# Will this change to a Trainium2 kernel pass its check?

The kernel runs 3 model parts in a row (w2v, aftf, olmo1) on the 8 cores of one Trainium2 chip. It is written with Tile and Bass and kept as a source tree under src/, which a build step joins into one file. The check builds it, runs it in the instruction-level simulator with the race detector on, and compares the outputs with a reference. The source before the change passes.

## The change

~~~diff
--- a/src/common/columns.py
+++ b/src/common/columns.py
@@ -1,19 +1,23 @@
 from src.common.base import BF16, F32, P
+from src.common.stream import fetch
 class Columns:
     def __init__(self):
-        self.views, self.tiles = {}, {}
+        self.views, self.tiles, self.staged = {}, {}, {}
     def load(self, env, space, bank, group, names, queue):
-        nc = env.nc
         rows = {n: env.ins[n].shape[0] // P for n in names}
         total = sum(rows.values())
         assert total <= P, (group, total)
         turned = self.tiles[group] = env.hold.tile([P, total], F32, f"cols_{group}")
         stage = space.tile([total, P], BF16, f"rows_{group}")
-        at = 0
+        at, transfers = 0, []
         for n in names:
-            queue.dma_start(stage[at : at + rows[n], :], env.ins[n][:].rearrange("(r c) -> r c", c=P))
+            transfers.append((stage[at : at + rows[n], :], env.ins[n][:].rearrange("(r c) -> r c", c=P)))
             self.views[n] = turned[:, at : at + rows[n]]
             at += rows[n]
+        fetch(env, env.tc.alloc_semaphore(f"cols_{group}"), stage, transfers, queue)
+        self.staged[group] = (stage, turned, total, bank)
+    def turn(self, env, group):
+        nc, (stage, turned, total, bank) = env.nc, self.staged.pop(group)
         ps = env.arena.bank(bank, [P, total], BF16, f"turn_{group}")
         nc.tensor.transpose(ps[:], stage[:], env.consts.identity[:total, :total])
         nc.vector.tensor_copy(turned[:], ps[:])
--- a/src/common/mlp.py
+++ b/src/common/mlp.py
@@ -10,20 +10,24 @@
         loads.append(up[:, :, j * BLOCK : (j + 1) * BLOCK])
         loads.append(down[:, j * TILES : (j + 1) * TILES, :])
     return loads
-class GeluMlp:
+class Pass:
     LEAD = 2
-    def __init__(self, env, blocks, h, b_up, acc, ups, hids, release):
-        self.env, self.blocks, self.h, self.b_up, self.acc = env, blocks, h, b_up, acc
+    def __init__(self, env, blocks, h, b_up, acc, ups, hids, js=range(HID // BLOCK), cols=slice(None), release=True):
+        self.env, self.blocks, self.h, self.b_up, self.acc, self.cols = env, blocks, h, b_up, acc, cols
         self.ups, self.hids, self.release, self.at, self.open = ups, hids, release, 0, {}
+        self.tiles = [j * TILES + i for j in js for i in range(TILES)]
     def left(self):
-        return HID_TILES + self.LEAD - self.at
+        return len(self.tiles) + self.LEAD - self.at
     def step(self, count=1):
         for _ in range(min(count, self.left())):
-            if self.at < HID_TILES:
-                self._up(self.at)
+            if self.at < len(self.tiles):
+                self._up(self.tiles[self.at])
             if self.at >= self.LEAD:
-                self._down(self.at - self.LEAD)
+                self._down(self.tiles[self.at - self.LEAD])
             self.at += 1
+    def run(self):
+        self.step(self.left())
+        return self
     def _up(self, t):
         nc, (j, i), ps = self.env.nc, divmod(t, TILES), self.ups()
         w = self.blocks[2 * j].view
@@ -36,7 +40,8 @@
         w = self.blocks[2 * j + 1].view
         for m in range(KT):
             start = t == 0 and self.acc.opens_bank(m)
-            nc.tensor.matmul(self.acc[m], w[:, i, m * P : (m + 1) * P], hid[:], start=start, stop=t == HID_TILES - 1, skip_group_check=True)
+            out = self.acc[m][:, self.cols]
+            nc.tensor.matmul(out, w[:, i, m * P : (m + 1) * P], hid[:], start=start, stop=t == HID_TILES - 1, skip_group_check=True)
         if self.release and i == TILES - 1:
             self.blocks[2 * j].done()
             self.blocks[2 * j + 1].done()
--- a/src/common/stream.py
+++ b/src/common/stream.py
@@ -11,9 +11,14 @@
         return one
     def done(self):
         self.stream.release(self)
+def fetch(env, sem, tile, transfers, queue=None):
+    with env.tc.tile_critical(name="fetch", done={(sem, 16 * len(transfers)): [tile]}):
+        for dst, src in transfers:
+            (queue or env.nc.sync).dma_start(dst, src).then_inc(sem, 16)
 class Stream:
     def __init__(self, env, slots):
         self.env, self.slots, self.blocks, self.loaded, self.freed = env, slots, [], 0, 0
+        self.sems = [env.tc.alloc_semaphore(f"slot{i}") for i in range(SLOTS)]
     def plan(self, loads):
         new = [Block(self, src if isinstance(src, list) else [src]) for src in loads]
         self.blocks += new
@@ -25,8 +30,8 @@
             for src in block.srcs:
                 _, k, n = src.shape
                 block.views.append(slot[:, at : at + k * n].rearrange("p (k n) -> p k n", k=k))
-                self.env.nc.sync.dma_start(block.views[-1], src)
                 at += k * n
+            fetch(self.env, self.sems[self.loaded % SLOTS], slot, list(zip(block.views, block.srcs)))
             self.loaded += 1
     def release(self, block):
         block.over = True
--- /dev/null
+++ b/src/common/warm.py
@@ -0,0 +1,8 @@
+from src.common.base import BANK, F32, P
+def warm(env, bank, us):
+    mean = env.consts.mean[:]
+    moving = mean.unsqueeze(1).broadcast_to([P, BANK // P, P])
+    ps = env.arena.bank(bank, [P, BANK], F32, "warm_ps")
+    for _ in range(round(us / 0.265)):
+        env.nc.tensor.matmul(ps[:].rearrange("p (t c) -> p t c", c=P), mean, moving, start=True, stop=True)
+
--- a/src/schedule.py
+++ b/src/schedule.py
@@ -12,10 +12,11 @@
 from src.common.env import Env
 from src.common.exchange import session
 from src.common.lands import FirstLands, LastLands
-from src.common.mlp import GeluMlp
+from src.common.mlp import Pass
 from src.common.project import Accumulators
 from src.common.rows import to_rows
 from src.common.stream import SLOT, Stream
+from src.common.warm import warm
 from src.olmo1 import config as olmo1_config
 from src.olmo1 import entry, finish, glu
 from src.olmo1 import loads as olmo1_loads
@@ -23,13 +24,13 @@
 from src.w2v import loads as w2v_loads
 from src.w2v import output, own
 from src.w2v.attend import attend
-from src.w2v.config import NEXT, OWN, REST
+from src.w2v.config import FULL, NEXT, OWN, REST
 def run(tc, ins, outs):
     with ExitStack() as st:
         env = Env(tc, tc.nc, ins, outs)
         env.arena = Arena(st, tc)
         env.hold = env.arena.space("hold")
-        st.enter_context(tc.manual_schedule(engines={ENG.PE}))
+        st.enter_context(tc.manual_schedule(engines={ENG.PE, ENG.SP}))
         env.consts, env.cols = Consts(env), Columns()
         env.stream = Stream(env, env.arena.space("ring").turns(SLOTS, [P, SLOT], BF16, "slot"))
         plan = env.stream.plan
@@ -48,34 +49,43 @@
     nc, arena = env.nc, env.arena
     w2v, aftf, _ = weights
     side = arena.space("lands", skip=12 * 1024)
-    side_rows = env.hold
+    rows, held = env.hold, {}
     def first_columns():
-        env.cols.load(env, side_rows, 5, "w2v_first", w2v_config.FIRST_VECTORS, nc.scalar)
-    attend(env, first_columns, w2v, lands.mix)
-    env.cols.load(env, side_rows, 6, "w2v", w2v_config.VECTORS, nc.gpsimd)
-    env.cols.load(env, side_rows, 7, "rest", aftf_config.VECTORS + olmo1_config.VECTORS, nc.gpsimd)
-    near = Near(env, side)
+        env.cols.load(env, rows, 5, "w2v_first", w2v_config.FIRST_VECTORS, nc.scalar)
+    def more_loads():
+        env.cols.load(env, rows, 6, "w2v", w2v_config.VECTORS, nc.sync)
+        env.cols.load(env, rows, 7, "rest", aftf_config.VECTORS + olmo1_config.VECTORS, nc.sync)
+        held["near"] = Near(env, side)
+        held["rows"] = own.load_rows(env, side)
+    attend(env, first_columns, more_loads, w2v, lands.mix)
+    env.cols.turn(env, "w2v")
+    env.cols.turn(env, "rest")
+    near = held["near"]
     near.exponentials()
+    warm(env, 4, 2.5)
     near.turn()
     tail = arena.space("work")
     z = tail.tile([P, KT, OWN], F32, "w2v_z")
     h2 = tail.tile([P, KT, OWN], BF16, "w2v_h2")
     y = env.hold.tile([P, KT, OWN], BF16, "y0")
-    hids = [tail.turns(4, [P, c.stop - c.start], BF16, f"w2v_hid{i}") for i, c in enumerate((NEXT, REST))]
+    every = slice(0, OWN)
+    hids = {c.stop: tail.turns(4, [P, c.stop - c.start], BF16, f"w2v_hid{c.start}_{c.stop}") for c in (NEXT, REST)}
     scratch = tail.over()
     zb = scratch.tile([P, KT, OWN], BF16, "w2v_zb")
-    res = own.residual(env, scratch)
+    res = own.residual(env, scratch, *held["rows"])
+    warm(env, 4, 2.5)
     own.out_project(env, w2v.w_o, lands.mix, res, z, zb)
+    wide_hids = scratch.turns(4, [P, OWN], BF16, "w2v_hid")
     own.norm(env, scratch, z, zb, h2)
-    def mlp(cols, banks, hid, release):
-        n = cols.stop - cols.start
-        ups = arena.banks((0, 1, 2), [P, n], F32, "w2v_up_ps")
-        acc = Accumulators(env, banks, n, f"w2v_acc{n}_")
-        return GeluMlp(env, w2v.mlp, h2[:, :, cols], env.cols["w2v_b_up"], acc, ups, hid, release), acc
-    first, first_acc = mlp(NEXT, (6,), hids[0], False)
-    rest, rest_acc = mlp(REST, (5, 7), hids[1], True)
-    first.step(first.left())
-    output.add_up(env, first_acc, z, y, NEXT)
+    acc = Accumulators(env, (5, 6, 7), OWN, "w2v_acc")
+    def mlp(js, cols, hid, release):
+        ups = arena.banks((0, 1, 2), [P, cols.stop - cols.start], F32, "w2v_up_ps")
+        return Pass(env, w2v.mlp, h2[:, :, cols], env.cols["w2v_b_up"], acc, ups, hid, js, cols, release)
+    mlp(range(0, FULL), every, wide_hids, True).run()
+    own.add_bias(env, z)
+    mlp(range(FULL, 8), NEXT, hids[NEXT.stop], False).run()
+    rest = mlp(range(FULL, 8), REST, hids[REST.stop], True)
+    output.add_up(env, acc, z, y, NEXT)
     rows = tail.over()
     x = y[:, :, NEXT]
     a = tail.over()
@@ -86,7 +96,7 @@
     norm.mean()
     norm.variance(load, then=tables.GELU)
     aftf_own.gather_norm(env, norm, h, lands.h1)
-    rest.step(12)
+    rest.step(10)
     b = a.over()
     f = Features(env, b, aftf, lands.h1, near.turned)
     f.keys()
@@ -97,22 +107,23 @@
     rest.step(2)
     f.mix(mix[:])
     env.links.scatter([(lands.mix1[:], mix[:])], "R p (S a) -> S p R a")
-    rest.step(rest.left())
-    output.add_up(env, rest_acc, z, y, REST)
+    rest.run()
+    output.add_up(env, acc, z, y, REST)
     c = a.over()
     o = aftf_own.Own(env, c, x, aftf.w_o, lands.mix1)
     o.project()
     o.second_norm()
     acc = Accumulators(env, (6,), 64, "aftf_acc")
+    every = slice(0, 64)
     hid = c.turns(4, [P, 64], BF16, "aftf_hid")
     ups = arena.banks((0, 1, 2), [P, 64], F32, "aftf_up_ps")
-    m = GeluMlp(env, aftf.mlp, o.h, env.cols["aftf_b_mup"], acc, ups, hid, True)
+    m = Pass(env, aftf.mlp, o.h, env.cols["aftf_b_mup"], acc, ups, hid)
     m.step(4)
     rows = c.over()
     env.links.gather(output.send_next(env, rows, y, lands.y0) + output.send_rest(env, rows, y, lands.y0), "R t d -> S (R t) d")
-    m.step(m.left())
+    m.run()
     y1 = env.hold.tile([P, KT, 64], BF16, "y1")
-    output.add_up(env, acc, o.z, y1, slice(0, 64))
+    output.add_up(env, acc, o.z, y1, every)
     env.nc.scalar.dma_start(env.outs[0][:, :], lands.y0)
     return y1, rows
 def last_layer(env, weights, lands, y1, tail):
--- a/src/w2v/attend.py
+++ b/src/w2v/attend.py
@@ -1,6 +1,6 @@
 from src.common import tables
-from src.common.base import BF16, P
-from src.w2v.config import HEAD_ROWS, TAIL, TOKENS
+from src.common.base import BF16, CORES, P
+from src.w2v.config import OWN
 from src.w2v.entry import Entry
 from src.w2v.maxima import Maxima
 from src.w2v.mixing import Mixing
@@ -20,17 +20,20 @@
     *(("E", 1, 0, 3), ("E", 1, 0, 4), ("E", 1, 1, 0), ("S", 1, 0), ("E", 1, 1, 1), ("F", 1, 0), ("S", 1, 1), ("E", 1, 1, 2), ("F", 1, 1)),
     *(("E", 1, 1, 3), ("E", 1, 1, 4), ("S", 1, 2), ("S", 1, 3), ("F", 1, 2), ("S", 1, 4), ("F", 1, 3), ("F", 1, 4)),
 ]
-def attend(env, first_columns, weights, own):
+def attend(env, first_columns, more_loads, weights, own):
     tables.switch(env, tables.LOGEXP)
     work, ring = env.arena.space("work"), env.arena.space("ring", skip=env.arena.base_of_slot(8))
     entry = Entry(env, ring)
-    entry.load()
+    first_columns()
+    entry.load(0, 2)
+    env.stream.fill(1)
+    entry.load(2, 5)
     env.stream.fill(8)
-    first_columns()
+    env.cols.turn(env, "w2v_first")
     heads = Heads(env, work)
     proj = Projection(env, ring, weights.qkv, entry.h, heads)
     proj.fold()
-    mix = work.tile([P, TOKENS], BF16, "mix")
+    mix = work.tile([P, CORES, OWN], BF16, "mix")
     maxima = Maxima(env, work, heads)
     mixing = Mixing(env, work, heads, proj.bias[:, 2:3], mix)
     def step(*names):
@@ -51,13 +54,12 @@
     for name in PROJECT:
         step(name)
     weights.qkv.done()
+    more_loads()
     env.stream.fill(16)
     for name in MIX_FIRST:
         step(name)
     mixing.more_banks()
     for name in MIX_SECOND:
         step(name)
-    pattern = "R p (S a) -> S p R a"
-    pairs = [(own[:, :, TAIL:], mix[:, 0:HEAD_ROWS]), (own[:, :, 0:TAIL], mix[:, HEAD_ROWS:TOKENS])]
-    env.links.scatter(pairs, pattern)
+    env.links.scatter([(own[:], mix[:])], "R p S a -> S p R a")
 
--- a/src/w2v/config.py
+++ b/src/w2v/config.py
@@ -15,6 +15,7 @@
 REST = slice(0, TAIL + EVEN)
 NEXT = slice(TAIL + EVEN, OWN)
 HEAD_ROWS = 1024
+FULL = 4
 FIRST_VECTORS = ["w2v_g_a", "w2v_b_a", "w2v_b_q", "w2v_b_k", "w2v_b_v"]
 VECTORS = ["w2v_b_o", "w2v_g_m", "w2v_b_m", "w2v_b_up", "w2v_b_down"]
 
--- a/src/w2v/entry.py
+++ b/src/w2v/entry.py
@@ -1,5 +1,6 @@
 from src.common.base import ALU, BF16, D, KT, P
 from src.common.norm import RowStats
+from src.common.stream import fetch
 from src.w2v.config import EPS, TILES, TOKENS
 ON_POOL = (4, 6, 8)
 class Entry:
@@ -10,10 +11,10 @@
         self.h = space.tile([P, KT, TOKENS], BF16, "h_all")
         self.stats, self.columns = RowStats(env, space, 2, 3), {}
         self.turned = env.arena.banks((0, 1), [P, KT, P], BF16, "turned")
-    def load(self):
+    def load(self, first, last):
         x = self.env.ins["w2v_x"][:, :].rearrange("(i t p) d -> i p t d", p=P, t=2)
-        for i, tile in enumerate(self.x):
-            self.env.nc.sync.dma_start(tile[:], x[i])
+        for i, tile in list(enumerate(self.x))[first:last]:
+            fetch(self.env, self.env.tc.alloc_semaphore(f"x_rows{i}"), tile, [(tile[:], x[i])])
     def turn(self, t):
         nc, x = self.env.nc, self.x[t // 2][:, t % 2, :]
         if t % 2 == 0:
--- a/src/w2v/mixing.py
+++ b/src/w2v/mixing.py
@@ -1,5 +1,5 @@
-from src.common.base import ACT, ALU, BANK, BF16, F32, P
-from src.w2v.config import CHUNKS, E, HEAD_ROWS, HEADS, SCALE, SEG, SEG_TILES, SEGS
+from src.common.base import ACT, ALU, BANK, BF16, CORES, F32, P
+from src.w2v.config import CHUNKS, E, HEADS, SCALE, SEG, SEG_TILES, SEGS, TAIL
 class Mixing:
     def __init__(self, env, space, heads, bias, mix):
         self.env, self.heads, self.bias, self.mix = env, heads, bias, mix
@@ -35,10 +35,13 @@
     def turn(self, s, i):
         nc, rows, tp = self.env.nc, self.open.pop((s, i)), self.turn_ps()
         nc.tensor.transpose(tp[:], rows[:].rearrange("p h e -> p (h e)"), self.env.consts.identity[:])
-        col = s * SEG + i * P
-        dst, src = self.mix[:, col : col + P], tp[:]
-        if col < HEAD_ROWS:
-            dst = dst.rearrange("p (two t) -> p two t", two=2)
-            src = src.rearrange("p (t two) -> p two t", two=2)
+        t = s * SEG_TILES + i
+        if t < CORES:
+            dst = self.mix[:, t, TAIL:].rearrange("p (two t) -> p two t", two=2)
+            src = tp[:].rearrange("p (t two) -> p two t", two=2)
+        else:
+            first = (t - CORES) * (P // TAIL)
+            dst = self.mix[:, first : first + P // TAIL, 0:TAIL]
+            src = tp[:].rearrange("p (o t) -> p o t", t=TAIL)
         nc.scalar.activation(dst, src, ACT.Identity, bias=self.bias)
 
--- a/src/w2v/output.py
+++ b/src/w2v/output.py
@@ -2,7 +2,7 @@
 from src.common.rows import to_rows
 from src.w2v.config import HEAD_ROWS, NEXT, REST, TAIL
 def add_up(env, acc, z, y, cols):
-    acc.drain(lambda ps, m: env.nc.vector.tensor_tensor(y[:, m, cols], ps, z[:, m, cols], ALU.add))
+    acc.drain(lambda ps, m: env.nc.vector.tensor_tensor(y[:, m, cols], ps[:, :, cols], z[:, m, cols], ALU.add))
 def _heads(land, parity):
     return land[0:HEAD_ROWS, :].rearrange("(r two) d -> two r d", two=2)[parity]
 def send_next(env, space, y, land):
--- a/src/w2v/own.py
+++ b/src/w2v/own.py
@@ -5,15 +5,16 @@
 from src.common.project import Accumulators, project
 from src.common.rows import from_rows
 from src.w2v.config import EPS, EVEN, HEAD_ROWS, ODD, OWN, TAIL
-def residual(env, space):
-    nc, b = env.nc, env.cols["w2v_b_o"]
+def load_rows(env, space):
+    pid, x, n = env.nc.sync.partition_id(), env.ins["w2v_x"], EVEN + ODD
+    rows = space.tile([n, D], BF16, "own_rows")
+    env.nc.sync.dma_start(rows[:], x[bass.ds(pid * n, n), :])
+    tail = space.tile([TAIL, D], BF16, "own_tail_rows")
+    env.nc.sync.dma_start(tail[:], x[bass.ds(pid * TAIL + HEAD_ROWS, TAIL), :])
+    return rows, tail
+def residual(env, space, rows, tail):
+    nc, b, n = env.nc, env.cols["w2v_b_o"], EVEN + ODD
     out = space.tile([P, KT, OWN], F32, "w2v_res")
-    pid, x = nc.sync.partition_id(), env.ins["w2v_x"]
-    n = EVEN + ODD
-    rows = space.tile([n, D], BF16, "own_rows")
-    nc.sync.dma_start(rows[:], x[bass.ds(pid * n, n), :])
-    tail = space.tile([TAIL, D], BF16, "own_tail_rows")
-    nc.sync.dma_start(tail[:], x[bass.ds(pid * TAIL + HEAD_ROWS, TAIL), :])
     ps = from_rows(env, 6, tail, TAIL, "own_tail")
     nc.vector.tensor_tensor(out[:, :, 0:TAIL], ps[:], b.unsqueeze(2).broadcast_to([P, KT, TAIL]), ALU.add)
     ps = from_rows(env, 7, rows, n, "own")
@@ -30,11 +31,12 @@
     acc.drain(add)
     for block in w_o:
         block.done()
+def add_bias(env, z):
+    bias = env.cols["w2v_b_down"]
+    env.nc.gpsimd.tensor_tensor(z[:], z[:], bias.unsqueeze(2).broadcast_to([P, KT, OWN]), ALU.add)
 def norm(env, space, z, zb, out):
     fn = FeatureNorm(env, space, 3, z[:], zb, EPS, "w2v_fn", env.cols["w2v_g_m"], env.cols["w2v_b_m"])
     fn.mean()
     fn.variance(then=tables.GELU)
     fn.finish(out)
-    bias = env.cols["w2v_b_down"]
-    env.nc.gpsimd.tensor_tensor(z[:], z[:], bias.unsqueeze(2).broadcast_to([P, KT, OWN]), ALU.add)
 
~~~

## Review

The change adds ENG.SP to the manual schedule, moves loads into tile_critical fetches with semaphores, and merges two MLP accumulators. In what order does src/schedule.py create spaces and issue loads, and which engines stand in the manual schedule before the change?

~~~text
$ cat -n src/schedule.py | sed -n '1,80p'
1	from contextlib import ExitStack
2	from src.aftf import config as aftf_config
3	from src.aftf import loads as aftf_loads
4	from src.aftf import own as aftf_own
5	from src.aftf.features import Features
6	from src.aftf.near import Near
7	from src.common import tables
8	from src.common.arena import SLOTS, Arena
9	from src.common.base import BF16, ENG, F32, KT, P
10	from src.common.columns import Columns
11	from src.common.consts import Consts
12	from src.common.env import Env
13	from src.common.exchange import session
14	from src.common.lands import FirstLands, LastLands
15	from src.common.mlp import GeluMlp
16	from src.common.project import Accumulators
17	from src.common.rows import to_rows
18	from src.common.stream import SLOT, Stream
19	from src.olmo1 import config as olmo1_config
20	from src.olmo1 import entry, finish, glu
21	from src.olmo1 import loads as olmo1_loads
22	from src.w2v import config as w2v_config
23	from src.w2v import loads as w2v_loads
24	from src.w2v import output, own
25	from src.w2v.attend import attend
26	from src.w2v.config import NEXT, OWN, REST
27	def run(tc, ins, outs):
28	    with ExitStack() as st:
29	        env = Env(tc, tc.nc, ins, outs)
30	        env.arena = Arena(st, tc)
31	        env.hold = env.arena.space("hold")
32	        st.enter_context(tc.manual_schedule(engines={ENG.PE}))
33	        env.consts, env.cols = Consts(env), Columns()
34	        env.stream = Stream(env, env.arena.space("ring").turns(SLOTS, [P, SLOT], BF16, "slot"))
35	        plan = env.stream.plan
36	        weights = (
37	            w2v_loads.Weights(plan(w2v_loads.loads(ins))),
38	            aftf_loads.Weights(plan(aftf_loads.loads(ins))),
39	            olmo1_loads.Weights(plan(olmo1_loads.loads(ins))),
40	        )
41	        lands = FirstLands(env)
42	        with session(env, lands, 4):
43	            y1, tail = first_layers(env, weights, lands)
44	        lands = LastLands(env)
45	        with session(env, lands, 6):
46	            last_layer(env, weights[2], lands, y1, tail)
47	def first_layers(env, weights, lands):
48	    nc, arena = env.nc, env.arena
49	    w2v, aftf, _ = weights
50	    side = arena.space("lands", skip=12 * 1024)
51	    side_rows = env.hold
52	    def first_columns():
53	        env.cols.load(env, side_rows, 5, "w2v_first", w2v_config.FIRST_VECTORS, nc.scalar)
54	    attend(env, first_columns, w2v, lands.mix)
55	    env.cols.load(env, side_rows, 6, "w2v", w2v_config.VECTORS, nc.gpsimd)
56	    env.cols.load(env, side_rows, 7, "rest", aftf_config.VECTORS + olmo1_config.VECTORS, nc.gpsimd)
57	    near = Near(env, side)
58	    near.exponentials()
59	    near.turn()
60	    tail = arena.space("work")
61	    z = tail.tile([P, KT, OWN], F32, "w2v_z")
62	    h2 = tail.tile([P, KT, OWN], BF16, "w2v_h2")
63	    y = env.hold.tile([P, KT, OWN], BF16, "y0")
64	    hids = [tail.turns(4, [P, c.stop - c.start], BF16, f"w2v_hid{i}") for i, c in enumerate((NEXT, REST))]
65	    scratch = tail.over()
66	    zb = scratch.tile([P, KT, OWN], BF16, "w2v_zb")
67	    res = own.residual(env, scratch)
68	    own.out_project(env, w2v.w_o, lands.mix, res, z, zb)
69	    own.norm(env, scratch, z, zb, h2)
70	    def mlp(cols, banks, hid, release):
71	        n = cols.stop - cols.start
72	        ups = arena.banks((0, 1, 2), [P, n], F32, "w2v_up_ps")
73	        acc = Accumulators(env, banks, n, f"w2v_acc{n}_")
74	        return GeluMlp(env, w2v.mlp, h2[:, :, cols], env.cols["w2v_b_up"], acc, ups, hid, release), acc
75	    first, first_acc = mlp(NEXT, (6,), hids[0], False)
76	    rest, rest_acc = mlp(REST, (5, 7), hids[1], True)
77	    first.step(first.left())
78	    output.add_up(env, first_acc, z, y, NEXT)
79	    rows = tail.over()
80	    x = y[:, :, NEXT]
~~~

src/schedule.py line 32 put PE alone in the manual schedule. What do the remaining lines of src/schedule.py scatter and place after the first MLP?

~~~text
$ cat -n src/schedule.py | sed -n '79,133p'
79	    rows = tail.over()
80	    x = y[:, :, NEXT]
81	    a = tail.over()
82	    norm = aftf_own.first_norm(env, a, x)
83	    h = a.tile([P, KT, 64], BF16, "aftf_h")
84	    mix = a.tile([P, aftf_config.TOKENS], BF16, "aftf_mix")
85	    load = tables.switch(env, tables.LOGEXP)
86	    norm.mean()
87	    norm.variance(load, then=tables.GELU)
88	    aftf_own.gather_norm(env, norm, h, lands.h1)
89	    rest.step(12)
90	    b = a.over()
91	    f = Features(env, b, aftf, lands.h1, near.turned)
92	    f.keys()
93	    f.values()
94	    f.gates()
95	    rest.step(2)
96	    f.turns()
97	    rest.step(2)
98	    f.mix(mix[:])
99	    env.links.scatter([(lands.mix1[:], mix[:])], "R p (S a) -> S p R a")
100	    rest.step(rest.left())
101	    output.add_up(env, rest_acc, z, y, REST)
102	    c = a.over()
103	    o = aftf_own.Own(env, c, x, aftf.w_o, lands.mix1)
104	    o.project()
105	    o.second_norm()
106	    acc = Accumulators(env, (6,), 64, "aftf_acc")
107	    hid = c.turns(4, [P, 64], BF16, "aftf_hid")
108	    ups = arena.banks((0, 1, 2), [P, 64], F32, "aftf_up_ps")
109	    m = GeluMlp(env, aftf.mlp, o.h, env.cols["aftf_b_mup"], acc, ups, hid, True)
110	    m.step(4)
111	    rows = c.over()
112	    env.links.gather(output.send_next(env, rows, y, lands.y0) + output.send_rest(env, rows, y, lands.y0), "R t d -> S (R t) d")
113	    m.step(m.left())
114	    y1 = env.hold.tile([P, KT, 64], BF16, "y1")
115	    output.add_up(env, acc, o.z, y1, slice(0, 64))
116	    env.nc.scalar.dma_start(env.outs[0][:, :], lands.y0)
117	    return y1, rows
118	def last_layer(env, weights, lands, y1, tail):
119	    space = env.arena.space("work")
120	    entry.norm_gather(env, space, y1, lands.unit)
121	    rows = to_rows(env, tail, 4, y1[:], 64, "y1")
122	    env.links.gather([(lands.y1, rows[:])], "R t d -> S (R t) d")
123	    h = entry.apply_gain(env, space, lands.unit)
124	    res = finish.residual(env, space, lands.y1)
125	    hid = glu.hidden(env, space, weights.glu, h)
126	    env.nc.scalar.dma_start(env.outs[1][:, :], lands.y1)
127	    parts = [space.tile([P, olmo1_config.WIDTH], BF16, f"part{t}") for t in range(2)]
128	    for t in range(2):
129	        glu.down_product(env, weights.down, hid, parts[t], t)
130	        finish.send_share(env, lands, parts[t], t)
131	    for t in range(2):
132	        finish.add_shares(env, space, lands, res, t)
133	        finish.store(env, lands, t)
~~~

src/schedule.py lines 79 to 116 showed that rest.step runs between AFTF stages, with one scatter to lands.mix1 (line 99) ahead of its last steps (line 100) and one gather into lands.y0 (line 112) after them. The new fetch fills the ring slots under tile_critical with a semaphore and a count in done. Which docs pages describe done and manual_schedule?

~~~text
$ grep -rnE 'done=|done=\{|manual_schedule' docs
(library or docs, not printed)
~~~

In docs/trainium-docs/programming-models/02-tile.md, line 147 says that values count from the section's entry and that sections can share a semaphore. Which conditions around that must a DMA fetch body meet, and what does the manual schedule do to waits?

~~~text
$ cat -n docs/trainium-docs/programming-models/02-tile.md | sed -n '116,195p'
(library or docs, not printed)
~~~

Line 147 of 02-tile.md says done values count from the section's entry, and line 184 that inside the manual region each engine listed for it issues in written order; so the counts of a shared slot semaphore start anew per section. Open hazards: PSUM banks 5 to 7 held longer, side rows in zone lands, SP order. Which zones do src/common/lands.py lands occupy?

~~~text
$ cat -n src/common/lands.py | sed -n '1,19p'
1	from src.common.base import BF16, CORES, D, KT, P
2	class FirstLands:
3	    def __init__(self, env):
4	        nc, space = env.nc, env.arena.space("lands")
5	        self.mix = space.tile([P, CORES, 160], BF16, "land_mix")
6	        self.h1 = space.tile([P, CORES, KT, 64], BF16, "land_h1")
7	        self.mix1 = space.tile([P, CORES, 64], BF16, "land_mix1")
8	        self.y0 = nc.dram_tensor("land_y0", [1280, D], BF16)[:, :]
9	    def all(self):
10	        return [self.mix[:], self.h1[:], self.mix1[:], self.y0]
11	class LastLands:
12	    def __init__(self, env):
13	        nc, space = env.nc, env.arena.space("lands")
14	        self.unit = space.tile([P, CORES, KT, 64], BF16, "land_unit")
15	        self.share = [space.tile([P, CORES, 256], BF16, f"land_share{t}") for t in range(2)]
16	        self.y2 = [space.tile([P, CORES, 256], BF16, f"land_y2_{t}") for t in range(2)]
17	        self.y1 = nc.dram_tensor("land_y1", [512, D], BF16)[:, :]
18	    def all(self):
19	        return [self.unit[:], *(t[:] for t in self.share), *(t[:] for t in self.y2), self.y1]
~~~

src/common/lands.py lines 4 to 7 put the SBUF landing tiles at the start of zone lands, the first a [P, CORES, 160] mix tile; the side space begins 12 KiB into the same zone. What are the sizes D, KT, TILES and HID that decide offsets and step counts?

~~~text
$ grep -rnE '^[A-Z_, ]+ = ' src
src/olmo1/config.py:2:TOKENS = 256
src/olmo1/config.py:3:ROW_TILES = TOKENS // P
src/olmo1/config.py:4:WIDTH = 2048
src/olmo1/config.py:6:HID = 1024
src/olmo1/config.py:7:HID_TILES = HID // P
src/olmo1/config.py:8:OWN = 64
src/olmo1/config.py:9:SENDERS = TOKENS // OWN
src/olmo1/config.py:10:EPS = 1e-6
src/olmo1/config.py:11:OUT = 256
src/olmo1/config.py:12:VECTORS = ["olmo1_g_m"]
src/olmo1/loads.py:4:PAIR = 2 * P
src/common/norm.py:22:    HALVES = (slice(0, KT // 2), slice(KT // 2, KT))
src/common/base.py:3:P = 128
src/common/base.py:4:CORES = 8
src/common/base.py:5:D = 1024
src/common/base.py:6:KT = D // P
src/common/base.py:9:ACT = mybir.ActivationFunctionType
src/common/base.py:10:ALU = mybir.AluOpType
src/common/base.py:11:AX = mybir.AxisListType
src/common/base.py:12:ENG = mybir.EngineType
src/common/base.py:13:PSUM = bass.MemoryType.PSUM
src/common/base.py:14:ALL = [list(range(CORES))]
src/common/base.py:15:BANK = 512
src/common/base.py:16:KIB = 1024
src/common/arena.py:4:SLOT_BYTES = 8 * KIB
src/common/arena.py:5:SLOTS = 16
src/common/arena.py:6:ZONES = dict(hold=11 * KIB, lands=24 * KIB + 512, work=44 * KIB, ring=SLOTS * SLOT_BYTES)
src/common/arena.py:7:LIMIT = 207 * KIB + 768
src/common/arena.py:8:ALIGN = 32
src/common/arena.py:9:BANK_BYTES = 2 * KIB
src/common/stream.py:3:SLOT = 4096
src/common/tables.py:2:LOGEXP = "natural_log_exp_and_others"
src/common/tables.py:3:GELU = "gelu_apprx_tanh_and_others"
src/common/tables.py:4:SILU = "silu_and_others"
src/common/tables.py:5:ORDER = mybir.DependencyInfo(mybir.DependencyClass.NoSync, mybir.DependencyReason.DATA)
src/common/mlp.py:3:HID = 4096
src/common/mlp.py:4:BLOCK = 512
src/common/mlp.py:5:TILES = BLOCK // P
src/common/mlp.py:6:HID_TILES = HID // P
src/common/mlp.py:14:    LEAD = 2
(77 lines in all)
~~~

src/common/base.py lines 5 and 6 give D 1024 and KT 8, so lands take 2560 + 8192 + 1024 = 11776 bytes, below the side offset of 12288. How does Accumulators in src/common/project.py divide banks and when does opens_bank hold?

~~~text
$ cat -n src/common/project.py | sed -n '1,19p'
1	from src.common.base import BANK, F32, KT, P
2	class Accumulators:
3	    def __init__(self, env, numbers, n, name):
4	        self.n, self.per = n, BANK // n
5	        assert len(numbers) * self.per >= KT
6	        self.held = [env.arena.bank(b, [P, self.per, n], F32, f"{name}{i}") for i, b in enumerate(numbers)]
7	    def __getitem__(self, m):
8	        return self.held[m // self.per][:, m % self.per, :]
9	    def opens_bank(self, m):
10	        return m % self.per == 0
11	    def drain(self, fn):
12	        for i, bank in enumerate(self.held):
13	            m = slice(i * self.per, min((i + 1) * self.per, KT))
14	            if m.start < KT:
15	                fn(bank[:, : m.stop - m.start, :], m)
16	def project(env, acc, weights, act):
17	    for m in range(KT):
18	        for k in range(KT):
19	            env.nc.tensor.matmul(acc[m], weights(k)[:, m * P : (m + 1) * P], act(k), start=k == 0, stop=k == KT - 1)
~~~

src/common/project.py line 4 gives 512 // 160 = 3 column groups per bank, so the new accumulator fills banks 5, 6 and 7 with 3, 3 and 2 groups. Which bank numbers does Features pass while the accumulator in 5 to 7 is live?

~~~text
$ cat -n src/aftf/features.py | sed -n '1,53p'
1	from src.common.base import ACT, ALU, AX, BF16, F32, KT, P
2	from src.aftf.config import TILES, TOKENS
3	class Features:
4	    def __init__(self, env, space, weights, h, near_t):
5	        self.env, self.weights, self.h, self.near_t = env, weights, h, near_t
6	        flat = [P, TOKENS]
7	        self.heavy, self.held = space.tile(flat, BF16, "heavy"), space.tile(flat, BF16, "heavy_v")
8	        self.gate, self.gated, self.inv = (space.tile(flat, F32, n) for n in ("gate", "gated", "den_inv"))
9	        self.rows = {n: space.tile([P, TILES, P], BF16, f"{n}_rows") for n in ("num", "den")}
10	        self.columns = {n: space.tile([P, 1], F32, n) for n in ("k_top", "k_shift", "half_bq")}
11	    def _project(self, j, bank):
12	        ps = self.env.arena.bank(bank, [P, TOKENS], F32, f"aftf_proj{j}")
13	        for k in range(KT):
14	            self.env.nc.tensor.matmul(ps[:], self.weights.kvq.views[j][:, k, :], self.h[:, :, k, :], start=k == 0, stop=k == KT - 1)
15	        return ps
16	    def keys(self):
17	        nc, b, ps = self.env.nc, self.env.cols["aftf_b_k"][:, 0:1], self._project(0, 3)
18	        top, shift = self.columns["k_top"], self.columns["k_shift"]
19	        nc.vector.tensor_reduce(top[:], ps[:], axis=AX.X, op=ALU.max)
20	        nc.vector.tensor_tensor(top[:], top[:], b, ALU.add)
21	        nc.vector.tensor_tensor(shift[:], b, top[:], ALU.subtract)
22	        nc.scalar.activation(self.heavy[:], ps[:], ACT.Exp, bias=shift[:])
23	    def values(self):
24	        ps = self._project(1, 4)
25	        self.env.nc.vector.scalar_tensor_tensor(self.held[:], ps[:], self.env.cols["aftf_b_v"][:, 0:1], self.heavy[:], ALU.add, ALU.mult)
26	    def gates(self):
27	        nc, ps, half = self.env.nc, self._project(2, 6), self.columns["half_bq"]
28	        nc.gpsimd.tensor_scalar(half[:], self.env.cols["aftf_b_q"][:, 0:1], 0.5, None, ALU.mult)
29	        nc.scalar.activation(self.gate[:], ps[:], ACT.Tanh, bias=half[:], scale=0.5)
30	        nc.gpsimd.tensor_scalar(self.gate[:], self.gate[:], 1.0, 0.5, ALU.add, ALU.mult)
31	        self.weights.kvq.done()
32	    def _turn(self, x, name, bank):
33	        ps = self.env.arena.bank(bank, [P, TILES, P], BF16, f"{name}_turn")
34	        for t in range(TILES):
35	            self.env.nc.tensor.transpose(ps[:, t, :], x[:, t * P : (t + 1) * P], self.env.consts.identity[:])
36	        return ps
37	    def turns(self):
38	        den, num = self._turn(self.heavy, "den", 3), self._turn(self.held, "num", 4)
39	        self.env.nc.scalar.copy(self.rows["den"][:], den[:])
40	        self.env.nc.vector.tensor_copy(self.rows["num"][:], num[:])
41	    def _sum(self, name, bank):
42	        acc = self.env.arena.bank(bank, [P, TOKENS], F32, f"{name}_ps")
43	        for r in range(TILES):
44	            c = slice(r * P, TOKENS)
45	            self.env.nc.tensor.matmul(acc[:, c], self.rows[name][:, r, :], self.near_t[:, r, c], start=r == 0, stop=r == TILES - 1, skip_group_check=True)
46	        return acc
47	    def mix(self, out):
48	        nc = self.env.nc
49	        den = self._sum("den", 3)
50	        nc.vector.reciprocal(self.inv[:], den[:])
51	        num = self._sum("num", 4)
52	        nc.vector.tensor_tensor(self.gated[:], num[:], self.gate[:], ALU.mult)
53	        nc.vector.tensor_tensor(out, self.gated[:], self.inv[:], ALU.mult)
~~~

src/aftf/features.py line 27 takes bank 6 for aftf_proj2 in gates, a file the change leaves alone, while the new accumulator holds bank 6 until rest.run and add_up REST. What do docs say of a pool tile with offset= placed over a tile that is still used later?

~~~text
$ grep -rnE offset= docs/trainium-docs/programming-models/02-tile.md
(library or docs, not printed)
~~~

02-tile.md line 48: the first write to a tile placed with offset= is held back until every overlapping tile that was written before it has been used for the last time. What do lines 20 to 70 say of a tile written earlier and used again after the overlapping one?

~~~text
$ cat -n docs/trainium-docs/programming-models/02-tile.md | sed -n '20,72p'
(library or docs, not printed)
~~~

02-tile.md line 48 names no exception for later uses, so bank 6 in gates looks like a cycle. Does src/aftf/near.py leave room for the own_rows and own_tail_rows tiles of 2048 bytes each in the 12800-byte side space?

~~~text
$ cat -n src/aftf/near.py | sed -n '1,23p'
1	from src.common.base import ACT, ALU, AX, BF16, F32, P
2	from src.aftf.config import TILES, TOKENS
3	class Near:
4	    def __init__(self, env, space):
5	        self.env = env
6	        self.pos = space.tile([P, TILES, TOKENS], BF16, "pos")
7	        self.rows = space.tile([P, TILES, TOKENS], BF16, "near_rows")
8	        self.top = space.tile([P, TILES], F32, "pos_top")
9	        self.turned = env.hold.tile([P, TILES, TOKENS], BF16, "near_t")
10	        env.nc.sync.dma_start(self.pos[:], env.ins["aftf_pos"][:, :].rearrange("(t p) r -> p t r", p=P))
11	    def exponentials(self):
12	        nc, near = self.env.nc, self.rows
13	        nc.vector.tensor_reduce(self.top[:], self.pos[:], axis=AX.X, op=ALU.max, negate=True)
14	        for t in range(TILES):
15	            nc.scalar.activation(near[:, t, :], self.pos[:, t, :], ACT.Exp, bias=self.top[:, t : t + 1])
16	        pattern = [[P, TILES], [-1, TOKENS]]
17	        nc.gpsimd.affine_select(near[:], near[:], pattern=pattern, compare_op=ALU.is_ge, fill=0.0, base=0, channel_multiplier=1)
18	    def turn(self):
19	        for r in range(TILES):
20	            ps = self.env.arena.bank(4 + r % 2, [P, TILES, P], BF16, "near_turn")
21	            for t in range(r, TILES):
22	                self.env.nc.tensor.transpose(ps[:, t, :], self.rows[:, t, r * P : (r + 1) * P], self.env.consts.identity[:])
23	            self.env.nc.vector.tensor_copy(self.turned[:, r, r * P :], ps[:, r:, :].rearrange("p t c -> p (t c)"))
~~~

src/aftf/near.py lines 6 to 9 put pos, near_rows and top on the side space and near_t in hold; with 4 x 512 BF16 these are 8224 bytes, leaving 4576 for 4096 of rows. Does src/common/mlp.py run each down step over all KT accumulator groups, bank 6 included, on PE, with a start flag at t 0?

~~~text
$ cat -n src/common/mlp.py | sed -n '1,42p'
1	from src.common.base import ACT, KT, P
2	from src.common.stream import row_tiles
3	HID = 4096
4	BLOCK = 512
5	TILES = BLOCK // P
6	HID_TILES = HID // P
7	def mlp_loads(w_up, w_down):
8	    up, down, loads = row_tiles(w_up), row_tiles(w_down), []
9	    for j in range(HID // BLOCK):
10	        loads.append(up[:, :, j * BLOCK : (j + 1) * BLOCK])
11	        loads.append(down[:, j * TILES : (j + 1) * TILES, :])
12	    return loads
13	class GeluMlp:
14	    LEAD = 2
15	    def __init__(self, env, blocks, h, b_up, acc, ups, hids, release):
16	        self.env, self.blocks, self.h, self.b_up, self.acc = env, blocks, h, b_up, acc
17	        self.ups, self.hids, self.release, self.at, self.open = ups, hids, release, 0, {}
18	    def left(self):
19	        return HID_TILES + self.LEAD - self.at
20	    def step(self, count=1):
21	        for _ in range(min(count, self.left())):
22	            if self.at < HID_TILES:
23	                self._up(self.at)
24	            if self.at >= self.LEAD:
25	                self._down(self.at - self.LEAD)
26	            self.at += 1
27	    def _up(self, t):
28	        nc, (j, i), ps = self.env.nc, divmod(t, TILES), self.ups()
29	        w = self.blocks[2 * j].view
30	        for k in range(KT):
31	            nc.tensor.matmul(ps[:], w[:, k, i * P : (i + 1) * P], self.h[:, k, :], start=k == 0, stop=k == KT - 1)
32	        hid = self.open[t] = self.hids()
33	        nc.scalar.activation(hid[:], ps[:], ACT.Gelu_apprx_tanh, bias=self.b_up[:, t : t + 1])
34	    def _down(self, t):
35	        nc, (j, i), hid = self.env.nc, divmod(t, TILES), self.open.pop(t)
36	        w = self.blocks[2 * j + 1].view
37	        for m in range(KT):
38	            start = t == 0 and self.acc.opens_bank(m)
39	            nc.tensor.matmul(self.acc[m], w[:, i, m * P : (m + 1) * P], hid[:], start=start, stop=t == HID_TILES - 1, skip_group_check=True)
40	        if self.release and i == TILES - 1:
41	            self.blocks[2 * j].done()
42	            self.blocks[2 * j + 1].done()
~~~

src/common/mlp.py lines 37 to 39 send every down step through all KT groups on PE, so bank 6 is written again by the rest steps after gates. Bank 6 remains the decisive hazard, from src/aftf/features.py line 27 and src/common/mlp.py lines 37 to 39. Does the check stop on that cycle?

## Verdict

1. The change merges two accumulators, NEXT in bank 6 and REST in banks 5 and 7, into one in banks 5, 6 and 7 (512 // 160 = 3 groups per bank), live until add_up REST.
2. Before, add_up NEXT drained bank 6 ahead of the AFTF stages, so gates could take bank 6 (src/aftf/features.py line 27).
3. Now gates is written after rest.step(10). The rest pass has 16 tiles plus LEAD 2, so 18 - 10 = 8 steps remain, and each down step writes all 8 groups (src/common/mlp.py line 37), bank 6 included.
4. Tile makes the first write of aftf_proj2 wait for the last use of the accumulator tile. PE is in the manual schedule, so the gates matmul stands ahead of those later PE matmuls: a cycle. This risk weighs most and likely fires.
5. Side space: 12800 bytes hold 8224 of Near plus 4096 of rows; lands end at 11776, below 12288. Closed.
6. Slot semaphores: done values count from section entry, and an increment of a listed semaphore is held back until the section before it on that semaphore has reached its full count (one from another core is not held back, and fetch has none). Closed.
7. Open, weighed lower: the semaphore total, the SP order in full, and PE and DVE sharing a bank.

Forecast: deadlock.

## The check

~~~text
tile_stack_w2v_aftf_olmo1.py: 36 modules, 1096 lines
E   concourse.bass_interp.DeadlockException: Deadlock detected!
E   Tile slot_2330 (needed by I-3946, InstRemoteWaitInc from src/common/stream.py:15) is waiting for a slot of tag 'offset=204288 bytes=8192 bufs=1 align_bytes=32' of pool 'arena' (bufs=1); all of that tag's slots are held by slot_711.
E   Tile aftf_proj2_2230 (needed by I-2231, InstMatmult from src/aftf/features.py:14) is waiting for a slot of tag 'offset=12288 bytes=2048 bufs=1 align_bytes=32' of pool 'banks' (bufs=1); all of that tag's slots are held by w2v_acc1_1301.
E   Tile aftf_res_2427 (needed by I-2431, InstTensorTensor from src/aftf/own.py:18) is waiting for a slot of tag 'offset=52736 bytes=2048 bufs=1 align_bytes=32' of pool 'arena' (bufs=1); live tiles on the bytes of that tag's free slots: heavy_2197, heavy_v_2198.
E   If the tiles on a line above must be live at the same time, raise bufs= for their tag or give some of them another tag.
E   If tiles on the same bytes must be live at the same time, give one of them other bytes, for example with offset= or a larger ring window.
Core 0 deadlocked waiting for tile slot slot_2330 (space=SB, bytes=1048576, tag=Some("offset=204288 bytes=8192 bufs=1 align_bytes=32_arena_95")) in I-3946
Core 0 deadlocked waiting for tile slot aftf_proj2_2230 (space=PSUM, bytes=262144, tag=Some("offset=12288 bytes=2048 bufs=1 align_bytes=32_banks_98")) in I-2231
Core 0 deadlocked waiting for tile slot aftf_res_2427 (space=SB, bytes=262144, tag=Some("offset=52736 bytes=2048 bufs=1 align_bytes=32_arena_95")) in I-2431
(cores stuck: [0]; every core's waits and its program are in check.log)
1 failed
~~~

## Finding the cause

The check stopped with a Tile deadlock: aftf_proj2_2230 waits for bank 6, held by w2v_acc1_1301, and two more tiles wait as well. Which further waiting instructions does check.log name?

~~~text
$ grep -rnE 'waiting for|waits for|held by|blocked|I-2231|I-3946|slot_711|w2v_acc1' check.log
2:Core 0, ins I-2232, InstMatmult from src/aftf/features.py:14 deadlocked waiting for instruction I-2231, InstMatmult from src/aftf/features.py:14 to start in instruction I-2232
3:Core 0, ins I-2233, InstMatmult from src/aftf/features.py:14 deadlocked waiting for instruction I-2232, InstMatmult from src/aftf/features.py:14 to start in instruction I-2233
4:Core 0, ins I-2234, InstMatmult from src/aftf/features.py:14 deadlocked waiting for instruction I-2233, InstMatmult from src/aftf/features.py:14 to start in instruction I-2234
5:Core 0, ins I-2235, InstMatmult from src/aftf/features.py:14 deadlocked waiting for instruction I-2234, InstMatmult from src/aftf/features.py:14 to start in instruction I-2235
6:Core 0, ins I-2236, InstMatmult from src/aftf/features.py:14 deadlocked waiting for instruction I-2235, InstMatmult from src/aftf/features.py:14 to start in instruction I-2236
7:Core 0, ins I-2237, InstMatmult from src/aftf/features.py:14 deadlocked waiting for instruction I-2236, InstMatmult from src/aftf/features.py:14 to start in instruction I-2237
8:Core 0, ins I-2238, InstMatmult from src/aftf/features.py:14 deadlocked waiting for instruction I-2237, InstMatmult from src/aftf/features.py:14 to start in instruction I-2238
9:Core 0, ins I-2240, InstActivation from src/aftf/features.py:29 deadlocked waiting for instruction I-2238, InstMatmult from src/aftf/features.py:14 to complete in instruction I-2240
10:Core 0, ins I-2241, InstTensorScalarPtr from src/aftf/features.py:30 deadlocked waiting for instruction I-2240, InstActivation from src/aftf/features.py:29 to complete in instruction I-2241
11:Core 0, ins I-2243, InstMatmult from src/common/mlp.py:35 deadlocked waiting for instruction I-2238, InstMatmult from src/aftf/features.py:14 to start in instruction I-2243
12:Core 0, ins I-2244, InstMatmult from src/common/mlp.py:35 deadlocked waiting for instruction I-2243, InstMatmult from src/common/mlp.py:35 to start in instruction I-2244
13:Core 0, ins I-2245, InstMatmult from src/common/mlp.py:35 deadlocked waiting for instruction I-2244, InstMatmult from src/common/mlp.py:35 to start in instruction I-2245
14:Core 0, ins I-2246, InstMatmult from src/common/mlp.py:35 deadlocked waiting for instruction I-2245, InstMatmult from src/common/mlp.py:35 to start in instruction I-2246
15:Core 0, ins I-2247, InstMatmult from src/common/mlp.py:35 deadlocked waiting for instruction I-2246, InstMatmult from src/common/mlp.py:35 to start in instruction I-2247
16:Core 0, ins I-2248, InstMatmult from src/common/mlp.py:35 deadlocked waiting for instruction I-2247, InstMatmult from src/common/mlp.py:35 to start in instruction I-2248
17:Core 0, ins I-2249, InstMatmult from src/common/mlp.py:35 deadlocked waiting for instruction I-2248, InstMatmult from src/common/mlp.py:35 to start in instruction I-2249
[cut]
~~~

The printed log lines 2 to 17 put I-2231 of gates at the head: the next matmuls of gates wait for it in a chain, and the matmuls of mlp.py line 35 wait behind them to start. These lines did not show slot_711 or aftf_res_2427. Does gates in bank 3, where keys has been read, let the check finish?

The message names aftf_proj2_2230, whose first matmul I-2231 (src/aftf/features.py line 14) waits for bank 6, offset 12288, held by w2v_acc1_1301. The change builds one accumulator over banks (5, 6, 7) in src/schedule.py and drains it for REST after rest.run, while gates at features.py line 27 still takes bank 6 between rest.step(10) and rest.step(2). PE issues in written order, so the gates matmul stands ahead of the matmuls of the remaining rest steps: those of _up at mlp.py line 35 and those of _down, which finish the accumulator. The printed check.log lines 11 to 17 show matmuls of line 35 waiting behind I-2238. The accumulator therefore never frees bank 6. The waits of slot_2330 and aftf_res_2427 likely follow from the stopped PE order. The line that set it off is the Accumulators call with banks (5, 6, 7).

~~~diff
--- a/src/aftf/features.py
+++ b/src/aftf/features.py
@@ -24,7 +24,7 @@
         ps = self._project(1, 4)
         self.env.nc.vector.scalar_tensor_tensor(self.held[:], ps[:], self.env.cols["aftf_b_v"][:, 0:1], self.heavy[:], ALU.add, ALU.mult)
     def gates(self):
-        nc, ps, half = self.env.nc, self._project(2, 6), self.columns["half_bq"]
+        nc, ps, half = self.env.nc, self._project(2, 3), self.columns["half_bq"]
         nc.gpsimd.tensor_scalar(half[:], self.env.cols["aftf_b_q"][:, 0:1], 0.5, None, ALU.mult)
         nc.scalar.activation(self.gate[:], ps[:], ACT.Tanh, bias=half[:], scale=0.5)
         nc.gpsimd.tensor_scalar(self.gate[:], self.gate[:], 1.0, 0.5, ALU.add, ALU.mult)
~~~

The build should get past the scheduler, since bank 3 is held by the key projection, whose readers at features.py lines 19 and 22 need no later PE work. The outputs should then match the reference, with the sharing of banks 5 to 7 by PE and DVE as the likely remaining risk.

~~~text
tile_stack_w2v_aftf_olmo1.py: 36 modules, 1096 lines
Relative error of output 0 in the simulator: 3.456e-03
Relative error of output 1 in the simulator: 4.556e-03
Relative error of output 2 in the simulator: 5.575e-03
1 passed
~~~

## Why

The change replaces the two w2v accumulators by one over banks 5, 6 and 7 in src/schedule.py. After gates in src/aftf/features.py line 27 takes bank 6 for aftf_proj2, the remaining rest steps still write that accumulator and add_up reads it for REST. PE, in the manual schedule, keeps those steps behind gates, while gates waits for the bank. The build stopped with aftf_proj2_2230 waiting on w2v_acc1_1301, and check.log shows matmuls of src/common/mlp.py waiting behind gates. With gates moved to bank 3 alone, the check passed; the waits of slot_2330 and aftf_res_2427 ended too, but no run isolates them.

In these versions, gates failed in the bank of an accumulator whose remaining matmuls were written after gates, and held in a bank whose earlier tiles had their last use written before gates.

Read before the verdict: src/schedule.py:1-80, src/schedule.py:79-133, docs/trainium-docs/programming-models/02-tile.md:116-195, src/common/lands.py:1-19, src/common/project.py:1-19, src/aftf/features.py:1-53, docs/trainium-docs/programming-models/02-tile.md:20-72, src/aftf/near.py:1-23, src/common/mlp.py:1-42.
